# Will this change to a Trainium2 kernel pass its check?

The kernel runs 3 model parts in a row (internlm, longf, tinymoe) on the 8 cores of one Trainium2 chip. It is written with Tile and Bass and kept as a source tree under src/, which a build step joins into one file. The check builds it, runs it in the instruction-level simulator with the race detector on, and compares the outputs with a reference. The source before the change passes.

## The change

~~~diff
--- a/src/longf/plan.py
+++ b/src/longf/plan.py
@@ -38,7 +38,6 @@
         self.near_hidden = s.take("near_hidden", [P, HIDDEN_STEPS, NEAR], BF16, "crit2")
         self.near_midT = s.take("near_midT", [P, STEPS, NEAR], BF16, "crit2")
         self.near_parts = s.take("near_parts", [NEAR, WIDTH], BF16, "attn2-crit2")
-        self.near_rows = s.take("near_rows", [NEAR_OWN, WIDTH], BF16, "crit2")
         self.near_out_rows = s.take("near_out_rows", [NEAR, WIDTH], BF16, "attn2-crit2")
         s = k.area(D + 1536, D + 3520)
         self.near_owners = s.take("near_owners", [NEAR, NEAR_OWN], BF16, "attn2-out")
@@ -48,6 +47,7 @@
         self.scratch = s.ring("scratch2", [P, 24], F32, 2, "crit2-ffn2")
     def _own(self, k):
         s = k.area(FIRST, BIASES)
+        self.near_rows = s.take("near_rows", [NEAR_OWN, WIDTH], BF16, "crit2-out")
         self.own_out = s.take("own_out", [NEAR_OWN, WIDTH], BF16, "crit2-out")
         self.midT = s.take("mid2T", [P, STEPS, OWN], BF16, "ffn2")
         s = k.area(WEIGHTS2, WEIGHTS2 + 4608)
--- a/src/score.py
+++ b/src/score.py
@@ -91,16 +91,16 @@
     flip_rows(), weigh2(0), mark(2), load_small(), load_lift(0, 1, after=2), load_lift(1, after=2), q(0, 0), q(0, 1), raise_query(), near_out(4),
     near(1), far_out(3), near(2), far_out(2), near(3), near(4), near(5), near(6),
     turn_query(), merge_gains(), far_out(4), weigh2(1), wake(4),
-    near(7), far_out(1), near(8), mark_sent(3), flip2(3), project2(3), load_lower(0, after=3), load_lift(2), flip_heads2(3), near(9),
-    flip_query(), load_own(), score(0), begin_weights(0),
+    near(7), far_out(1), near(8), mark_sent(3), flip2(3), project2(3), load_lower(0, after=3), load_lift(2), flip_heads2(3),
+    flip_query(), load_own(), score(0),
 )
 TINYMOE = (
-    flip3(), keep3(), end_weights(0), links(1), flip_weights2(0), mix2(0), weigh2(2), flip_weights2(1), lift(0, 0), mix2(1),
-    lift(0, 1), flip_weights2(2), weigh2(3), mix2(2), flip_weights(0), lift(0, 2), lift(0, 3), flip_weights2(3), mix2(3), own(0), mix(0),
-    load_lower(1), load_lift(3),
-    load_lower(2), lift(1, 0), scales(), lift(1, 1), lift(1, 2), factors(), gate(0), lift(1, 3), gate(1),
-    spread_norm(0), spread_norm(1), lower(0), lift(2, 0), lift(2, 1), own(1), lift(2, 2), lift(2, 3), own(2),
-    mark_sent(6), load_lift(4, after=6), load_lower(3), load_lower(4), gate(2), lower(1), expert(3), own_lift(0), own_lift(1), own_lift(2),
+    flip3(), keep3(), begin_weights(0), links(1), flip_weights2(0), lift(0, 0), end_weights(0), lift(0, 1), mix2(0), weigh2(2), lift(0, 2),
+    flip_weights2(1), mix2(1), lift(0, 3), flip_weights(0), flip_weights2(2), weigh2(3), lift(1, 0), mix2(2), mix(0), scales(), lift(1, 1),
+    flip_weights2(3), lift(1, 2), mix2(3), own(0),
+    load_lower(1), load_lift(3), load_lower(2), factors(), gate(0), lift(1, 3), near(9), gate(1), spread_norm(0), spread_norm(1), lower(0),
+    lift(2, 0), lift(2, 1), own(1), lift(2, 2), lift(2, 3),
+    own(2), mark_sent(6), load_lift(4, after=6), load_lower(3), load_lower(4), gate(2), lower(1), expert(3), own_lift(0), own_lift(1), own_lift(2),
     own_lower(0), own_lower(1), own(3), own_lower(2), own_lower(3), own(4), far_out(0), near_out(0), send_far(),
     store_near(1, 2, 3, 4), store_far(), expert(4), own(5), lower(4), finish(0), own(6), finish(1), finish(2),
 )
~~~

## Review

The change moves near_rows to another area and reorders the score and TINYMOE steps. Which areas, tags and neighbours surround near_rows in src/longf/plan.py before the change?

~~~text
$ cat -n src/longf/plan.py | sed -n '1,80p'
1	from src.common.arena import D
2	from src.common.memory import BIASES, EARLY, FIRST, GATHERED, LATE, PARTS, WEIGHTS2, WORK, WORK_END, X_OWN
3	from src.common.types import BF16, CORES, F32, P
4	from src.longf.config import HALF, HEADS, HIDDEN_STEPS, NEAR, NEAR_OWN, NEAR_TILES, OWN, QKV, ROWS, STEPS, TILES, TOKENS, WIDTH
5	class Plan:
6	    def __init__(self, k):
7	        a = k.arena
8	        s = k.area(WEIGHTS2, X_OWN)
9	        self.w_qkv = s.take("w2_qkv", [P, STEPS, QKV], BF16, "load-attn2")
10	        self.w_o = s.take("w2_o", [P, STEPS, WIDTH], BF16, "load-ffn2")
11	        self.w_up = s.take("w2_up", [P, STEPS, HIDDEN_STEPS * P], BF16, "load-ffn2")
12	        self.w_down = s.take("w2_down", [P, HIDDEN_STEPS, WIDTH], BF16, "load-ffn2")
13	        s = k.area(BIASES, WORK)
14	        self.rows = s.take("rows", [ROWS, WIDTH], BF16, "load-ffn2")
15	        self.b_up = s.take("b_up", [HIDDEN_STEPS, P], BF16, "load-ffn2")
16	        self._attention(k)
17	        self._near(k)
18	        self._own(k)
19	    def _attention(self, k):
20	        s = k.area(EARLY, LATE)
21	        self.weights = s.ring("weights2", [P, 3, P], BF16, 4, "attn2-crit2")
22	        self.weightsT = s.ring("weights2T", [P, 3, P], BF16, 4, "attn2-crit2")
23	        self.small = s.ring("small2", [P, 4, HEADS], F32, 4, "attn2-crit2")
24	        self.qkv = s.take("qkv2", [P, TILES, QKV], BF16, "attn2-crit2")
25	        self.qkT = s.take("qk2T", [P, 2, TOKENS], BF16, "attn2-crit2")
26	        s = k.area(WORK, WORK_END - 1760)
27	        self.mix = s.take("mix2", [P, TOKENS], BF16, "attn2-ffn2")
28	        self.mix_all = s.take("mix2_all", [P, CORES, OWN], BF16, "attn2-ffn2")
29	        self.scored, self.weighted, self.flipped = {}, {}, {}
30	    def _near(self, k):
31	        s = k.area(LATE, LATE + 24_576)
32	        self.xT = s.ring("x2T", [P, STEPS, P], BF16, 2, "attn2-crit2")
33	        self.near_wide = s.ring("near_wide", [NEAR, WIDTH], BF16, 1, "crit2")
34	        self.near_mix = s.take("near_mix", [P, NEAR], BF16, "attn2-crit2")
35	        self.near_mix_all = s.take("near_mix_all", [P, CORES, NEAR], BF16, "attn2-crit2")
36	        self.near_mask = s.take("near_mask", [NEAR, NEAR_TILES * P], BF16, "attn2-crit2")
37	        self.picks = [s.take("pick", [P, NEAR], BF16, "attn2-crit2") for _ in range(2)]
38	        self.near_hidden = s.take("near_hidden", [P, HIDDEN_STEPS, NEAR], BF16, "crit2")
39	        self.near_midT = s.take("near_midT", [P, STEPS, NEAR], BF16, "crit2")
40	        self.near_parts = s.take("near_parts", [NEAR, WIDTH], BF16, "attn2-crit2")
41	        self.near_rows = s.take("near_rows", [NEAR_OWN, WIDTH], BF16, "crit2")
42	        self.near_out_rows = s.take("near_out_rows", [NEAR, WIDTH], BF16, "attn2-crit2")
43	        s = k.area(D + 1536, D + 3520)
44	        self.near_owners = s.take("near_owners", [NEAR, NEAR_OWN], BF16, "attn2-out")
45	        self.norms = s.take("norms", [P, 2, HALF], BF16, "attn2-ffn2")
46	        self.params = s.take("params", [P, 2 * STEPS + 1, 8], F32, "attn2-ffn2")
47	        s = k.area(WORK_END - 1760, WORK_END - 160)
48	        self.scratch = s.ring("scratch2", [P, 24], F32, 2, "crit2-ffn2")
49	    def _own(self, k):
50	        s = k.area(FIRST, BIASES)
51	        self.own_out = s.take("own_out", [NEAR_OWN, WIDTH], BF16, "crit2-out")
52	        self.midT = s.take("mid2T", [P, STEPS, OWN], BF16, "ffn2")
53	        s = k.area(WEIGHTS2, WEIGHTS2 + 4608)
54	        self.hidden = s.take("hidden2", [P, HIDDEN_STEPS, TOKENS], BF16, "ffn2-out")
55	        self.wide = s.take("wide2", [P, HALF], BF16, "ffn2-out")
56	        self.y = s.take("y2", [P, HALF], BF16, "ffn2-out")
57	        s = k.area(WEIGHTS2 + 4608, WEIGHTS2 + 13_824)
58	        self.part = s.take("part2", [P, TILES, WIDTH], BF16, "moe")
59	        s = k.area(GATHERED + 12_288, GATHERED + 20_480)
60	        self.midT_all = s.take("mid2T_all", [P, CORES, STEPS, OWN], BF16, "attn2-ffn2")
61	        self.x_own = s.take("x2_own", [P, HALF], BF16, "attn2-ffn2")
62	        s = k.area(PARTS, FIRST)
63	        self.parts = [s.take("parts2", [P, TILES // 2, WIDTH], BF16, "ffn2") for _ in range(TILES // 2)]
~~~

plan.py lines 31 to 63 showed near_rows as line 41 in the LATE area with tag crit2, own_out as line 51 in FIRST to BIASES with tag crit2-out, and mid2T beside it with tag ffn2. The area of near_rows moves to FIRST through BIASES in the changed plan.py. Which lines of src name near_rows, own_out and the constants FIRST and BIASES?

~~~text
$ grep -rnE 'near_rows|own_out|midT\b|FIRST|BIASES|crit2-out' src
src/schedule.py:169:            lambda: (output3.partial(k, p, self.sums), output3.scatter(self.link, p), output3.residual(k, p, self.two.own_out)),
src/internlm/plan.py:2:from src.common.memory import FIRST, GATHERED, WORK, WORK_END, X_OWN, Y_ALL
src/internlm/plan.py:16:        self.first_xT = a.sbuf("first_xT", [P, STEPS, P], BF16, FIRST, "attn1-attn2")
src/common/memory.py:7:FIRST = PARTS + 6144
src/common/memory.py:8:BIASES = FIRST + 4096
src/common/memory.py:9:WORK = BIASES + 1792
src/longf/tokens.py:4:from src.longf.config import FIRST_TILE, STEPS, TILES
src/longf/tokens.py:6:    return before.y_near[FIRST_TILE + j][:].rearrange("t r c -> t (r c)")
src/longf/config.py:17:FIRST_TILE = 1
src/longf/near.py:46:            scale_and_shift(k.nc, engine, plan.near_midT[:, s, :], bank[:, n, :], gain, bias)
src/longf/near.py:52:        pairs = [(plan.w_up[:, s, f * P : (f + 1) * P], plan.near_midT[:, s, :]) for s in range(STEPS)]
src/longf/near.py:60:        chain(k.nc, out[h][:, n * P : (n + 1) * P], [(plan.near_midT[:, s, :], k.consts.eighth[:])], start=False, stop=False)
src/longf/near.py:72:    norm_rows(k, plan, plan.near_rows[:], plan.near_sums)
src/longf/near.py:73:    rows.gather(link, plan.near_out_rows[:], plan.near_rows[:])
src/longf/near.py:75:    source = plan.near_rows
src/longf/near.py:80:            k.nc.vector.tensor_tensor(plan.own_out[:, half], source[:, half], bank[:], op)
src/longf/near.py:81:        source = plan.own_out
src/longf/plan.py:2:from src.common.memory import BIASES, EARLY, FIRST, GATHERED, LATE, PARTS, WEIGHTS2, WORK, WORK_END, X_OWN
src/longf/plan.py:13:        s = k.area(BIASES, WORK)
src/longf/plan.py:39:        self.near_midT = s.take("near_midT", [P, STEPS, NEAR], BF16, "crit2")
src/longf/plan.py:41:        self.near_rows = s.take("near_rows", [NEAR_OWN, WIDTH], BF16, "crit2")
src/longf/plan.py:50:        s = k.area(FIRST, BIASES)
src/longf/plan.py:51:        self.own_out = s.take("own_out", [NEAR_OWN, WIDTH], BF16, "crit2-out")
src/longf/plan.py:52:        self.midT = s.take("mid2T", [P, STEPS, OWN], BF16, "ffn2")
src/longf/plan.py:62:        s = k.area(PARTS, FIRST)
src/longf/own.py:39:        scale_and_shift(k.nc, ("dve", "act")[h], plan.midT[:, s, :], bank[:, b, h * OWN : (h + 1) * OWN], gain, bias)
src/longf/own.py:40:    link.gather(plan.midT_all[:], plan.midT[:], "R p s t -> S p R s t")
src/longf/own.py:66:            pair = (plan.midT[:, h * BLOCKS + b, :], k.consts.ident[:])
~~~

The grep showed FIRST to BIASES as 4096 bytes, also home of first_xT with tag attn1-attn2. Hazards so far: near_rows over own_out, mid2T or first_xT, and reordered steps. Which functions of near.py write and read near_rows?

~~~text
$ cat -n src/longf/near.py | sed -n '1,80p'
1	from src.common import rows
2	from src.common.consts import MASKED, keep
3	from src.common.evac import copy
4	from src.common.norms import row_stats, scale_and_shift, standardize
5	from src.common.pe import chain, cut, flip
6	from src.common.types import ALU, BF16, F32, FN, P
7	from src.longf.config import EPS, HALF, HIDDEN_STEPS, NEAR, NEAR_OWN, NORMS, ROW_DOWN, ROW_NORMS, ROW_O, ROWS, STEPS, WIDTH, WINDOW, WORKERS
8	from src.longf.params import norm_of
9	from src.longf.tokens import rows_of
10	HALVES = (slice(0, HALF), slice(HALF, WIDTH))
11	def constants(k, plan):
12	    nc = k.nc
13	    for n, pick in enumerate(plan.picks):
14	        nc.gpsimd.memset(pick[:], 1.0)
15	        keep(nc, pick[:], -2, ALU.is_equal, n * P - 1, 1, 0.0)
16	    nc.gpsimd.memset(plan.near_mask[:], 0.0)
17	    keep(nc, plan.near_mask[:], 1, ALU.is_ge, WINDOW - 1, -2, MASKED)
18	    keep(nc, plan.near_mask[:], -1, ALU.is_ge, WINDOW + 1, 2, MASKED)
19	    k.consts.spread_owners(plan.near_owners[:])
20	def half_tiles(k, name, count=NEAR):
21	    return [k.near.take(name, [count, HALF], F32) for _ in range(2)]
22	def wide_chain(k, out, pairs, start, stop, halves=(0, 1)):
23	    for h in halves:
24	        chain(k.nc, out[h][:], [(lhsT, rhs[:, HALVES[h]]) for lhsT, rhs in pairs], start=start, stop=stop)
25	def begin_projection(k, plan, before):
26	    out = plan.near_out = half_tiles(k, "near_out")
27	    bias = (k.consts.row(ROW_O, ROWS, NEAR), plan.rows[:])
28	    wide_chain(k, out, [bias, *((pick[:], rows_of(before, n)) for n, pick in enumerate(plan.picks))], True, False)
29	def end_projection(k, plan):
30	    wide_chain(k, plan.near_out, [(plan.near_mix_all[:, r, :], plan.w_o[:, r, :]) for r in range(WORKERS)], False, True)
31	def norm_rows(k, plan, out, sums):
32	    count, halves = out.shape[0], [t[:] for t in sums]
33	    scratch = plan.scratch.take()[:count]
34	    row_stats(k.nc, scratch[:, 12:14], halves, scratch[:, 0:12])
35	    standardize(k.nc, [out[:, half] for half in HALVES], halves, scratch[:, 12:14], EPS, scratch[:, 14:17], k.consts.half[:count, :])
36	def norm_mid(k, plan):
37	    plan.near_mid = plan.near_wide.take()
38	    norm_rows(k, plan, plan.near_mid[:], plan.near_out)
39	def flip_mid(k, plan):
40	    for h, engine in enumerate(("act", "dve")):
41	        bank = k.flips.take("flip", [P, STEPS // 2, NEAR], BF16)
42	        flip(k.nc, bank, cut(plan.near_mid[:, HALVES[h]]), k.consts.ident)
43	        for n in range(STEPS // 2):
44	            s = h * STEPS // 2 + n
45	            gain, bias = norm_of(plan, "a", s)
46	            scale_and_shift(k.nc, engine, plan.near_midT[:, s, :], bank[:, n, :], gain, bias)
47	def lift(k, plan):
48	    bank = k.sums.take("near_hidden", [P, HIDDEN_STEPS, NEAR], F32)
49	    ones = k.consts.ident[0:HIDDEN_STEPS, 0:HIDDEN_STEPS].unsqueeze(2).to_broadcast([HIDDEN_STEPS, HIDDEN_STEPS, NEAR])
50	    k.nc.tensor.matmul(bank[:], lhsT=plan.b_up[:], rhs=ones, start=True, stop=False)
51	    for f in range(HIDDEN_STEPS):
52	        pairs = [(plan.w_up[:, s, f * P : (f + 1) * P], plan.near_midT[:, s, :]) for s in range(STEPS)]
53	        chain(k.nc, bank[:, f, :], pairs, start=False, stop=f == HIDDEN_STEPS - 1)
54	    k.nc.scalar.activation(plan.near_hidden[:], bank[:], FN.Gelu_apprx_tanh)
55	def begin_lower(k, plan):
56	    out = plan.near_down = half_tiles(k, "near_down")
57	    wide_chain(k, out, [(k.consts.row(ROW_DOWN, ROWS, NEAR, k.consts.eighth), plan.rows[:])], True, False)
58	    for s in range(STEPS):
59	        h, n = divmod(s, STEPS // 2)
60	        chain(k.nc, out[h][:, n * P : (n + 1) * P], [(plan.near_midT[:, s, :], k.consts.eighth[:])], start=False, stop=False)
61	def lower(k, link, plan):
62	    pairs = [(plan.near_hidden[:, f, :], plan.w_down[:, f, :]) for f in range(HIDDEN_STEPS)]
63	    part = plan.near_wide.take()
64	    for h, engine in enumerate(("act", "dve")):
65	        wide_chain(k, plan.near_down, pairs, False, True, [h])
66	        copy(k.nc, engine, part[:, HALVES[h]], plan.near_down[h][:])
67	    rows.scatter(link, plan.near_parts[:], part[:])
68	def sum_parts(k, plan):
69	    plan.near_sums = half_tiles(k, "near_sum", NEAR_OWN)
70	    wide_chain(k, plan.near_sums, [(plan.near_owners[:], plan.near_parts[:])], True, True)
71	def norm_sums(k, link, plan):
72	    norm_rows(k, plan, plan.near_rows[:], plan.near_sums)
73	    rows.gather(link, plan.near_out_rows[:], plan.near_rows[:])
74	def keep_rows(k, plan):
75	    source = plan.near_rows
76	    for op, name in ((ALU.mult, "g_m"), (ALU.add, "b_m")):
77	        spread = half_tiles(k, "spread", NEAR_OWN)
78	        wide_chain(k, spread, [(k.consts.row(ROW_NORMS + NORMS.index(name), ROWS, NEAR_OWN), plan.rows[:])], True, True)
79	        for half, bank in zip(HALVES, spread):
80	            k.nc.vector.tensor_tensor(plan.own_out[:, half], source[:, half], bank[:], op)
~~~

near.py showed standardize (line 35, reached from line 72 through norm_rows) writing near_rows, rows.gather reading it at line 73, and a later vector read into own_out in keep_rows. Hazards: PSUM banks from k.near, and near_rows lifetime. Which step names lead to which functions in the first part of schedule.py?

~~~text
$ cat -n src/schedule.py | sed -n '1,80p'
1	from contextlib import ExitStack
2	from src import score
3	from src.common.exchange import exchange
4	from src.common.pe import keep_warm
5	from src.common.program import Program
6	from src.common.types import ENGINE, F32, P
7	from src.internlm import attention as attention1
8	from src.internlm import loads as loads1
9	from src.internlm import output as output1
10	from src.internlm import qkv as qkv1
11	from src.internlm import tokens as tokens1
12	from src.internlm.config import TILES as TILES1
13	from src.internlm.plan import Plan as Plan1
14	from src.longf import attention as attention2
15	from src.longf import loads as loads2
16	from src.longf import near, own
17	from src.longf import params as params2
18	from src.longf import qkv as qkv2
19	from src.longf import tokens as tokens2
20	from src.longf.plan import Plan as Plan2
21	from src.tinymoe import experts as experts3
22	from src.tinymoe import loads as loads3
23	from src.tinymoe import output as output3
24	from src.tinymoe import tokens as tokens3
25	from src.tinymoe.pipeline import Pipeline
26	from src.tinymoe.plan import Plan as Plan3
27	LATER_SENDS = 14
28	class Schedule:
29	    def __init__(self, k):
30	        self.k = k
31	        self.one, self.two, self.three = Plan1(k), Plan2(k), Plan3(k)
32	        self.links = ExitStack()
33	        self.link = self.mark = None
34	        self.steps = self.internlm() | self.longf() | self.tinymoe()
35	    def connect(self, outs, sends, stream=None, spare=0):
36	        self.links.close()
37	        self.link = self.links.enter_context(exchange(self.k.tc, outs, sends, stream, spare))
38	    def play(self, steps):
39	        for step in steps:
40	            self.mark = step.after
41	            self.steps[step.name](*step.numbers)
42	    def load(self, loads):
43	        self.k.stream.load(loads, self.mark)
44	    def begin(self):
45	        self.load(loads1.first_loads(self.k, self.one))
46	        self.core, self.pool_core = self.k.nc.sync.partition_id(), self.k.nc.gpsimd.partition_id()
47	        self.connect([t[:] for t in self.one.mix_all[1:-1] + [self.one.y_near[i] for i in (1, 2, 3)]], 2 * TILES1 - 4, spare=LATER_SENDS)
48	    def internlm(self):
49	        k, p = self.k, self.one
50	        def kv(i, c):
51	            if c == 0:
52	                qkv1.open_bank(k, p, i)
53	            qkv1.project(k, p, i, c, (1, 2), c == 0, (i, c) == (0, 1))
54	        def q(i, c):
55	            if (i, c) == (0, 0):
56	                qkv1.open_bank(k, p, i)
57	            qkv1.project(k, p, i, c, (0,), (i, c) == (0, 0), c == 1)
58	        return {
59	            "load_w_o": lambda: self.load(loads1.output_loads(k, p, self.pool_core)),
60	            "stats": lambda i: tokens1.statistics(k, p, i, self.pool_core),
61	            "square": lambda i, half: tokens1.square_half(k, p, i, half),
62	            "add_squares": lambda i: tokens1.add_squares(k, p, i, self.pool_core),
63	            "flip": lambda i: tokens1.flip_tokens(k, p, i),
64	            "spread_gain": lambda: tokens1.spread_gain(k, p),
65	            "scale": lambda i: tokens1.scale_tokens(k, p, i),
66	            "kv": kv,
67	            "q": q,
68	            "raise_heads": lambda i: qkv1.scale_heads(k, p, i),
69	            "raise_key": lambda: qkv1.scale_heads(k, p, 0, qkv1.KEY),
70	            "raise_query": lambda: qkv1.scale_heads(k, p, 0, qkv1.QUERY),
71	            "turn": lambda i: qkv1.turn_heads(k, p, i),
72	            "turn_key": lambda: qkv1.turn_heads(k, p, 0, qkv1.KEY),
73	            "turn_query": lambda: qkv1.turn_heads(k, p, 0, qkv1.QUERY),
74	            "flip_key": lambda: qkv1.flip_heads(k, p, 0, qkv1.KEY),
75	            "flip_query": lambda: qkv1.flip_heads(k, p, 0, qkv1.QUERY),
76	            "flip_heads": lambda i: qkv1.flip_heads(k, p, i),
77	            "weigh": lambda i: attention1.weigh(k, p, i),
78	            "begin_weights": lambda i: attention1.begin_weights(k, p, i),
79	            "end_weights": lambda i: attention1.end_weights(k, p, i),
80	            "flip_weights": lambda i, *engines: attention1.flip_weights(k, p, i, engines or ("dve", "act")),
~~~

In the second part of schedule.py, which function is near(9)?

~~~text
$ cat -n src/schedule.py | sed -n '81,160p'
81	            "score": lambda i: attention1.score_heads(k, p, i),
82	            "mix": lambda i: attention1.mix_values(k, self.link, p, i),
83	            "near_out": lambda i: output1.project_near(k, self.link, p, i),
84	            "far_out": lambda i: output1.project_far(k, p, i),
85	            "send_far": lambda: output1.send_far(self.link, p),
86	            "store_near": lambda *tiles: output1.store_near(k, p, tiles),
87	            "store_far": lambda: output1.store_far(k, self.link, p),
88	        }
89	    def longf(self):
90	        k, p = self.k, self.two
91	        def near_links():
92	            arrivals = (p.near_mix_all, p.near_parts, p.near_out_rows, self.one.mix_all[-1], self.one.y_near[4])
93	            self.connect([t[:] for t in arrivals], 5, "near")
94	        def last_links():
95	            arrivals = (p.mix_all, p.midT_all, *p.parts, self.three.parts, self.three.y_all, self.one.mix_all[0])
96	            self.connect([*(t[:] for t in arrivals), self.one.far[:, :, :]], 9, "last")
97	        group = attention2.near_group()
98	        tile = attention2.tile_group
99	        near_steps = (
100	            lambda: near.begin_projection(k, p, self.one),
101	            lambda: near.end_projection(k, p),
102	            lambda: near.norm_mid(k, p),
103	            lambda: near.flip_mid(k, p),
104	            lambda: near.lift(k, p),
105	            lambda: near.begin_lower(k, p),
106	            lambda: near.lower(k, self.link, p),
107	            lambda: near.sum_parts(k, p),
108	            lambda: near.norm_sums(k, self.link, p),
109	            lambda: near.keep_rows(k, p),
110	        )
111	        near_attention = (
112	            lambda: attention2.score_heads(k, p, group),
113	            lambda: attention2.soften(k, p, group),
114	            lambda: attention2.flip_weights(k, p, group),
115	            lambda: (attention2.mix_values(k, p, group, p.near_mix[:]), attention2.gather_near(self.link, p)),
116	        )
117	        own_steps = (
118	            lambda: attention2.scatter_own(self.link, p),
119	            lambda: own.project(k, p),
120	            lambda: own.gather_mid(k, self.link, p),
121	            lambda: own.scatter_parts(self.link, p, 0),
122	            lambda: own.scatter_parts(self.link, p, 1),
123	            lambda: own.finish(k, p),
124	            lambda: own.send(self.link, p),
125	        )
126	        return {
127	            "mark": lambda n: k.marks.pass_by(k.nc.tensor, n),
128	            "mark_sent": lambda n: k.marks.pass_by(k.nc.gpsimd, n),
129	            "hold_sends": lambda n: k.marks.hold_sends(n),
130	            "late_consts": lambda: k.consts.late(),
131	            "wake": lambda n: keep_warm(k.nc, k.flips.take("warm", [P, P], F32)[:], k.consts.ident[:], n),
132	            "warm": lambda n, bank=0: keep_warm(k.nc, k.arena.psum("warm", [P, 512], F32, bank)[:], p.w_o[:, 0, 0:512], 2 * n),
133	            "near_consts": lambda: near.constants(k, p),
134	            "flip_rows": lambda: params2.flip_rows(k, p),
135	            "spread_norm": lambda n: own.spread_norm(k, p, n),
136	            "flip2": lambda j: tokens2.flip_tokens(k, p, self.one, j),
137	            "project2": lambda j: qkv2.project(k, p, j),
138	            "flip_heads2": lambda j: qkv2.flip_heads(k, p, j),
139	            "links": lambda n: (near_links, last_links)[n](),
140	            "load_heads": lambda: self.load(loads2.head_loads(k, p, self.pool_core)),
141	            "load_biases": lambda: self.load(loads2.bias_loads(k, p, self.core)),
142	            "load_rows": lambda: self.load(loads2.row_loads(k, p)),
143	            "load_own": lambda: loads2.load_own_rows(k, p, self.one),
144	            "weigh2": lambda j: attention2.weigh(k, p, tile(j)),
145	            "flip_weights2": lambda j: attention2.flip_weights(k, p, tile(j)),
146	            "mix2": lambda j: attention2.mix_values(k, p, tile(j), attention2.owned(p, j)),
147	            "near_attend": lambda n: near_attention[n](),
148	            "near": lambda n: near_steps[n](),
149	            "own": lambda n: own_steps[n](),
150	            "own_lift": lambda f: own.lift(k, p, f),
151	            "own_lower": lambda j: [own.lower(k, p, j, h) for h in range(2)],
152	        }
153	    def tinymoe(self):
154	        k, p = self.k, self.three
155	        sums, hidden = {}, {}
156	        def lift(x, *quarters):
157	            for quarter in quarters or range(4):
158	                experts3.lift(k, p, x, quarter, sums.setdefault(x, []))
159	        def gate(x):
160	            hidden[x] = experts3.gate(k, p, x, sums[x])
~~~

schedule.py line 109 showed that near(9) is keep_rows. Hazards: area overlap and PSUM ring order. The grep printed src/common/memory.py with FIRST, BIASES and WORK. How does memory.py define the bounds of the areas?

~~~text
$ cat -n src/common/memory.py | sed -n '1,60p'
1	from src.common.arena import C, D, END
2	from src.common.program import CONSTANTS_END
3	WEIGHTS2 = CONSTANTS_END
4	X_OWN = WEIGHTS2 + 23_040
5	Y_ALL = X_OWN + 2560
6	PARTS = Y_ALL + 8192
7	FIRST = PARTS + 6144
8	BIASES = FIRST + 4096
9	WORK = BIASES + 1792
10	WORK_END = END
11	EARLY = C
12	LATE = C + 12_288
13	GATHERED = D + 8192
~~~

internlm plan line 16 puts first_xT at FIRST for attn1-attn2, so crit2 does not clash by tag. By the longf config, do near_rows, own_out and mid2T fit in the 4096 bytes?

~~~text
$ cat -n src/longf/config.py | sed -n '1,50p'
1	TOKENS = 512
2	WIDTH = 768
3	TILES = TOKENS // 128
4	HEAD = 64
5	HEADS = 2
6	WORKERS = 6
7	STEPS = WIDTH // 128
8	QKV = 3 * HEADS * HEAD
9	HIDDEN = 3072
10	HIDDEN_STEPS = HIDDEN // 8 // 128
11	OWN = TOKENS // 8
12	ROWS_A_TILE = OWN // TILES
13	HALF = WIDTH // 2
14	SCALE = 0.125
15	EPS = 1e-5
16	WINDOW = 128
17	FIRST_TILE = 1
18	NEAR = 96
19	NEAR_TILES = 3
20	NEAR_OWN = NEAR // 8
21	NORMS = ("g_a", "b_a", "g_m", "b_m")
22	ROW_QKV, ROW_O, ROW_DOWN, ROW_NORMS = 0, 1, 2, 3
23	ROWS = ROW_NORMS + len(NORMS)
~~~

The config gave WIDTH 768, NEAR_OWN 12 and OWN 64, so near_rows 1536, own_out 1536 and mid2T 768 bytes make 3840 of 4096. In the tinymoe plan, which memory do the expert weights use, and from which phase?

~~~text
$ cat -n src/tinymoe/plan.py | sed -n '1,60p'
1	from src.common.arena import A, B, C, D
2	from src.common.memory import GATHERED, WORK, WORK_END
3	from src.common.types import BF16, F32, P
4	from src.tinymoe.config import EXPERTS, HIDDEN, HIDDEN_STEPS, SOURCE_WIDTH, STEPS, TOKENS, WIDTH
5	MATRIX = 12_288
6	PLACES = (
7	    (A, "attn1-moe", A + 2 * MATRIX, "attn2-moe"),
8	    (B, "load-moe", B + 2 * MATRIX, "crit2-moe"),
9	    (C + MATRIX, "ffn2-moe", C, "moe"),
10	    (A, "moe2", A + 2 * MATRIX, "moe2"),
11	    (B, "moe2", B + 2 * MATRIX, "moe2"),
12	)
13	class Plan:
14	    def __init__(self, k):
15	        a = k.arena
16	        self.gate, self.up, self.down = [], [], []
17	        for lift, lift_life, lower, lower_life in PLACES:
18	            self.gate.append(a.sbuf("gate", [P, STEPS, HIDDEN], BF16, lift, lift_life))
19	            self.up.append(a.sbuf("up", [P, STEPS, HIDDEN], BF16, lift + MATRIX, lift_life))
20	            self.down.append(a.sbuf("down", [P, HIDDEN_STEPS, WIDTH], BF16, lower, lower_life))
21	        s = k.area(WORK + 2048, WORK_END - 1760)
22	        self.hT = s.take("hT", [P, STEPS, TOKENS], BF16, "moe-moe2")
23	        self.gated = s.ring("gated", [P, HIDDEN_STEPS, TOKENS], F32, 2, "moe-moe2")
24	        self.lifted = s.ring("lifted", [P, HIDDEN_STEPS, TOKENS], F32, 2, "moe-moe2")
25	        self.root = s.take("root3", [P, TOKENS], F32, "moe-moe2")
26	        self.factor = s.take("factor", [P, EXPERTS, TOKENS], F32, "moe-moe2")
27	        source = SOURCE_WIDTH // P
28	        d = k.area(D + 3520, GATHERED)
29	        self.scale = d.take("scale3", [TOKENS, 1], F32, "moe")
30	        self.high = d.take("high", [TOKENS, 1], BF16, "moe")
31	        self.low = d.take("low", [TOKENS, 1], F32, "moe")
32	        self.scales = d.take("scales", [TOKENS, 2, TOKENS], BF16, "moe")
33	        self.yT = d.take("yT", [P, source, TOKENS], BF16, "moe-moe2")
34	        self.squares = d.take("squares", [P, source, TOKENS], BF16, "moe")
35	        self.hidden = k.area(D, D + 1536).ring("hidden3", [P, HIDDEN_STEPS, TOKENS], BF16, 2, "moe-moe2")
36	        s = k.area(WORK_END - 160, WORK_END)
37	        self.gain_raw = s.take("gain3", [P, STEPS // 2, 2], BF16, "attn2-moe2")
38	        self.merged = s.take("merged", [P, 2, STEPS], F32, "attn2-moe2")
39	        self.gates = s.take("gates", [TOKENS, EXPERTS], BF16, "attn2-moe2")
40	        s = k.area(GATHERED + 4096, GATHERED + 12_288)
41	        self.parts = s.take("parts3", [TOKENS, WIDTH], BF16, "ffn2-out")
42	        self.y_all = s.take("y3_all", [TOKENS, WIDTH], BF16, "ffn2-out")
43	        self.part = a.sbuf("part3", [TOKENS, WIDTH], BF16, C, "moe2-out")
~~~

Open hazard: near(9) and lift on shared banks. memory.py takes CONSTANTS_END from src/common/program.py. Which PSUM banks do the pools near, flips, sums and the others own?

~~~text
$ cat -n src/common/program.py | sed -n '1,60p'
1	from src.common.arena import END, SMALL, Area, Arena, Banks
2	from src.common.consts import Consts
3	from src.common.order import Marks
4	from src.common.stream import Stream
5	CONSTANTS_END = SMALL + 1312
6	class Program:
7	    def __init__(self, tc, ins, outs, stack):
8	        self.tc, self.nc, self.ins, self.outs = tc, tc.nc, ins, outs
9	        self.arena = Arena(tc, stack)
10	        self.consts = Consts(self.nc, Area(self.arena, SMALL, CONSTANTS_END))
11	        self.marks = Marks(tc)
12	        self.stream = Stream(tc, self.marks)
13	        self.flips = Banks(self.arena, [0, 1])
14	        self.spread = Banks(self.arena, [2, 3, 4, 5])
15	        self.pairs = Banks(self.arena, [2, 3])
16	        self.wide = Banks(self.arena, [2, 3, 4, 5], width=2)
17	        self.turns = Banks(self.arena, [5, 4])
18	        self.mixes = Banks(self.arena, [5])
19	        self.heads = Banks(self.arena, [6, 7])
20	        self.outputs = Banks(self.arena, [7])
21	        self.far = Banks(self.arena, [6, 7])
22	        self.near = Banks(self.arena, [2, 3])
23	        self.scores = Banks(self.arena, [4, 5, 0, 1, 4, 5, 4, 5, 4, 5])
24	        self.sums = Banks(self.arena, [6, 7])
25	        self.lifts = Banks(self.arena, [2, 3, 4, 5])
26	        self.lone = Banks(self.arena, [0])
27	        self.own = Banks(self.arena, [0, 4, 5])
28	    def area(self, start=CONSTANTS_END, end=END):
29	        return Area(self.arena, start, end)
~~~

program.py lines 13 to 27 listed the bank rings: near and lifts share banks 2 and 3. schedule.py line 158 sends lift to experts3. Since lift interleaves with the attention, which banks do lift and gate use in experts.py?

~~~text
$ cat -n src/tinymoe/experts.py | sed -n '1,80p'
1	from src.common.pe import chain
2	from src.common.types import ALU, F32, FN, P
3	from src.tinymoe.config import BANK_COLUMNS, EXPERTS, HIDDEN_STEPS, STEPS, TOKENS, WIDTH
4	from src.tinymoe.tokens import ORDER
5	def lift_banks(k, count=2):
6	    return [k.lifts.take("lift", [P, HIDDEN_STEPS, TOKENS], F32) for _ in range(count)]
7	def lift_matrix(k, plan, w, bank, steps):
8	    for f in steps:
9	        last = chain(k.nc, bank[:, f, :], [(w[:, s, f * P : (f + 1) * P], plan.hT[:, s, :]) for s in ORDER])
10	    return last
11	def lift(k, plan, x, quarter, sums):
12	    which, half = divmod(quarter, 2)
13	    if half == 0:
14	        sums += lift_banks(k, 1)
15	    lift_matrix(k, plan, (plan.gate, plan.up)[which][x], sums[which], (2 * half, 2 * half + 1))
16	def gate(k, plan, x, sums):
17	    nc = k.nc
18	    gated, lifted, hidden = plan.gated.take(), plan.lifted.take(), plan.hidden.take()
19	    wide = [P, HIDDEN_STEPS, TOKENS]
20	    nc.vector.tensor_tensor(gated[:], sums[0][:], plan.root[:].unsqueeze(1).to_broadcast(wide), ALU.mult)
21	    nc.scalar.activation(gated[:], gated[:], FN.Silu)
22	    nc.vector.tensor_tensor(lifted[:], sums[1][:], plan.factor[:, x, :].unsqueeze(1).to_broadcast(wide), ALU.mult)
23	    nc.vector.tensor_tensor(hidden[:], gated[:], lifted[:], ALU.mult)
24	    return hidden
25	def lower(k, plan, x, hidden, sums):
26	    for c, bank in enumerate(sums):
27	        for f in range(HIDDEN_STEPS):
28	            columns = plan.down[x][:, f, c * BANK_COLUMNS : (c + 1) * BANK_COLUMNS]
29	            first, last = (x, f) == (0, 0), (x, f) == (EXPERTS - 1, HIDDEN_STEPS - 1)
30	            end = k.nc.tensor.matmul(bank[:], lhsT=hidden[:, f, :], rhs=columns, start=first, stop=last, skip_group_check=True)
31	    return end
32	def output_banks(k):
33	    return [k.arena.psum("down3", [TOKENS, BANK_COLUMNS], F32, bank) for bank in (1, 6, 7)][: WIDTH // BANK_COLUMNS]
~~~

Lifts fill banks 2 to 5 in order and gate(0) precedes the new near(9) on banks 2 and 3. Removing near_rows also moves near_out_rows down 1536 bytes. In src/tinymoe/tokens.py, what reads near_out_rows and the sums banks of scales and factors?

~~~text
$ cat -n src/tinymoe/tokens.py | sed -n '1,60p'
1	from src.common.norms import scale_and_shift
2	from src.common.pe import chain, flip
3	from src.common.types import ALU, BF16, F32, FN, P
4	from src.longf.config import NORMS, ROW_NORMS
5	from src.longf.params import norm_of, pair_columns
6	from src.tinymoe.config import EPS, EXPERTS, SOURCE_WIDTH, STEPS, TOKENS
7	SOURCE_STEPS = SOURCE_WIDTH // P
8	ORDER = [n + at for n in range(SOURCE_STEPS) for at in range(0, STEPS, SOURCE_STEPS)]
9	def merge_gains(k, plan, before):
10	    for which in range(2):
11	        row = ROW_NORMS + NORMS.index(("g_m", "b_m")[which])
12	        source = before.params[:, SOURCE_STEPS : 2 * SOURCE_STEPS, row]
13	        for at in range(0, STEPS, SOURCE_STEPS):
14	            gain = plan.gain_raw[:].rearrange("p s b -> p (s b)")[:, at : at + SOURCE_STEPS]
15	            k.nc.vector.tensor_tensor(plan.merged[:, which, at : at + SOURCE_STEPS], source, gain, ALU.mult)
16	def flip_tokens(k, plan, before):
17	    plan.banks = []
18	    for b in range(2):
19	        bank = k.flips.take("flip", [P, SOURCE_STEPS // 2, TOKENS], BF16)
20	        flip(k.nc, bank, [before.near_out_rows[:, pair_columns(n)] for n in range(b, SOURCE_STEPS, 2)], k.consts.ident)
21	        plan.banks.append(bank)
22	    for n in ORDER:
23	        gain, bias = (plan.merged[:, which, n : n + 1] for which in range(2))
24	        scale_and_shift(k.nc, ("dve", "act")[n % 2], plan.hT[:, n, :], plan.banks[n % 2][:, n % SOURCE_STEPS // 2, :], gain, bias)
25	def keep_tokens(k, plan, before):
26	    for n in range(SOURCE_STEPS):
27	        gain, bias = norm_of(before, "m", n, pairs=True)
28	        scale_and_shift(k.nc, ("dve", "act")[n % 2], plan.yT[:, n, :], plan.banks[n % 2][:, n // 2, :], gain, bias)
29	def scales(k, plan):
30	    nc = k.nc
31	    nc.scalar.activation(plan.squares[:], plan.yT[:], FN.Square)
32	    total = k.sums.take("squares", [TOKENS, 1], F32)
33	    chain(nc, total[:], [(plan.squares[:, n, :], k.consts.one[:]) for n in range(SOURCE_STEPS)])
34	    nc.vector.tensor_scalar(plan.scale[:], total[:], scalar1=1.0 / SOURCE_WIDTH, scalar2=EPS, op0=ALU.mult, op1=ALU.add)
35	    nc.gpsimd.tensor_tensor(plan.scale[:], plan.scale[:], k.consts.half[:TOKENS, :], ALU.pow)
36	    nc.vector.tensor_copy(plan.high[:], plan.scale[:])
37	    nc.vector.tensor_tensor(plan.low[:], plan.scale[:], plan.high[:], ALU.subtract)
38	    for n, part in enumerate((plan.high, plan.low)):
39	        nc.vector.tensor_scalar_mul(plan.scales[:, n, :], k.consts.ident[:TOKENS, :TOKENS], part[:])
40	def factors(k, plan):
41	    nc = k.nc
42	    both = [plan.scales[:, n, :] for n in range(2)]
43	    root = k.sums.take("root", [P, TOKENS], F32)
44	    chain(nc, root[:], [(k.consts.one[:TOKENS, :].to_broadcast([TOKENS, P]), scale) for scale in both])
45	    nc.vector.tensor_copy(plan.root[:], root[:])
46	    factor = k.sums.take("factor", [P, EXPERTS, TOKENS], F32)
47	    for x in range(EXPERTS):
48	        chain(nc, factor[:, x, :], [(plan.gates[:, x : x + 1].to_broadcast([TOKENS, P]), scale) for scale in both])
49	    nc.vector.tensor_copy(plan.factor[:], factor[:])
~~~

tokens.py showed flip_tokens reading near_out_rows, and scales and factors reading their own sums banks on vector. The expert 2 gate matrix at C+12288 now overlaps near_out_rows, and load_lift(2) stands ahead of flip3 in the step list. In which order and on which queue does src/tinymoe/loads.py put the expert 2 loads of gate and up?

~~~text
$ cat -n src/tinymoe/loads.py | sed -n '1,50p'
1	from src.common.stream import Load
2	from src.common.types import P
3	PIECES = 2
4	def small_loads(k, plan):
5	    yield Load(plan.gates, plan.gates[:], k.ins["tinymoe_gates"][:, :])
6	    yield Load(plan.gain_raw, plan.gain_raw[:], k.ins["tinymoe_g_m"][:].rearrange("(s p b) -> p s b", p=P, b=2), "gpsimd")
7	def pieces(tile, out, src):
8	    size = out.shape[1] // PIECES
9	    for c in range(PIECES):
10	        rows = slice(c * size, (c + 1) * size)
11	        yield Load(tile, out[:, rows, :], src[:, rows, :])
12	def lift_loads(k, plan, x, which):
13	    for name, tile in [(("gate", plan.gate[x]), ("up", plan.up[x]))[n] for n in which]:
14	        src = k.ins[f"tinymoe_w_{name}"][x, :, :].rearrange("(s p b) n -> p s (b n)", p=P, b=2)
15	        yield from pieces(tile, tile[:].rearrange("p (s b) n -> p s (b n)", b=2), src)
16	def lower_loads(k, plan, x):
17	    tile = plan.down[x]
18	    yield from pieces(tile, tile[:], k.ins["tinymoe_w_down"][x, :, :].rearrange("(s p) n -> p s n", p=P))
~~~

loads3 puts expert 2 gate before up on sync. rows.gather and collective internals were not opened and stay open at low weight. Does the changed kernel pass the check?

## Verdict

1. near_rows moves to FIRST, and near(9), begin_weights(0), end_weights(0), lifts and mix(0) are reordered. near_rows 1536, own_out 1536 and mid2T 768 bytes make 3840 of 4096. first_xT there ends by phase attn2; q(0, 1) precedes near(8), the first write of near_rows.
2. near_out_rows drops from LATE+12288 to LATE+10752, so it leaves expert 2's up matrix for its gate matrix. Formerly up waited for flip3 on sync; now gate, just ahead in that queue, waits for it. load_own still follows both, so no new cycle is seen.
3. PSUM: lifts(0) take banks 2 and 3. lift(1, 0) takes bank 4. near(9) takes 2 and 3 after gate(0), before lift(2, 0). scales and factors empty their sums banks themselves.
4. Sends: mix(0) and own(0) swap. Collective internals were not read and stay open. The weightiest risk, step 2, likely comes out harmless.

Forecast: passes.

## The check

~~~text
tile_stack_internlm_longf_tinymoe.py: 40 modules, 1576 lines
Relative error of output 0 in the simulator: 3.709e-03
Relative error of output 1 in the simulator: 6.801e-03
Relative error of output 2 in the simulator: 7.846e-03
1 passed
~~~

## What the pass rests on

The changed kernel passed, with largest relative error 7.846e-03. The collective internals left open did not make it fail, though the pass does not say why. Is the place of near(9) behind gate(0), with both on banks 2 and 3, what keeps the vector and tensor engines out of a cycle of waits?

In src/score.py gate(0) stands ahead of near(9). lift(0) fills banks 2 and 3, and gate(0) reads them on vector (experts.py lines 20 and 22). keep_rows in near.py takes the same banks for its spread tiles and reads them on vector at line 80. With near(9) ahead of gate(0), its first matmul waits for the read in gate(0) of the lift tile on bank 2, which stands on vector behind the reads of keep_rows, and those wait for that matmul. If each engine keeps to the written order here, Tile's scheduler should refuse the kernel as a deadlock.

~~~diff
--- a/src/score.py
+++ b/src/score.py
@@ -98,7 +98,7 @@
     flip3(), keep3(), begin_weights(0), links(1), flip_weights2(0), lift(0, 0), end_weights(0), lift(0, 1), mix2(0), weigh2(2), lift(0, 2),
     flip_weights2(1), mix2(1), lift(0, 3), flip_weights(0), flip_weights2(2), weigh2(3), lift(1, 0), mix2(2), mix(0), scales(), lift(1, 1),
     flip_weights2(3), lift(1, 2), mix2(3), own(0),
-    load_lower(1), load_lift(3), load_lower(2), factors(), gate(0), lift(1, 3), near(9), gate(1), spread_norm(0), spread_norm(1), lower(0),
+    load_lower(1), load_lift(3), load_lower(2), factors(), near(9), gate(0), lift(1, 3), gate(1), spread_norm(0), spread_norm(1), lower(0),
     lift(2, 0), lift(2, 1), own(1), lift(2, 2), lift(2, 3),
     own(2), mark_sent(6), load_lift(4, after=6), load_lower(3), load_lower(4), gate(2), lower(1), expert(3), own_lift(0), own_lift(1), own_lift(2),
     own_lower(0), own_lower(1), own(3), own_lower(2), own_lower(3), own(4), far_out(0), near_out(0), send_far(),
~~~

Likely a deadlock at the build: Tile's scheduler should report the near(9) spread matmul waiting for the release of a lift bank that gate(0) still has to read on vector, behind keep_rows.

~~~text
tile_stack_internlm_longf_tinymoe.py: 40 modules, 1576 lines
E   concourse.bass_interp.DeadlockException: Deadlock detected!
E   Tile up_91_203 (needed by I-4767, InstRemoteWaitInc from src/common/stream.py:19) is waiting for a slot of tag 'up_91' (without tag= or offset=, a tile's tag is its name) of pool 'arena' (bufs=1); live tiles on the bytes of that tag's free slots: up_82_194.
E   Tile spread_321_2984 (needed by I-2986, InstMatmult from src/common/pe.py:6) is waiting for a slot of tag 'spread_321' (without tag= or offset=, a tile's tag is its name) of pool 'banks' (bufs=1); live tiles on the bytes of that tag's free slots: lift_283_2637.
E   If tiles on the same bytes must be live at the same time, give one of them other bytes, for example with offset= or a larger ring window.
Core 0 deadlocked waiting for tile slot up_91_203 (space=SB, bytes=1572864, tag=Some("up_91_arena_97")) in I-4767
Core 0 deadlocked waiting for tile slot spread_321_2984 (space=PSUM, bytes=262144, tag=Some("spread_321_banks_100")) in I-2986
(cores stuck: [0]; every core's waits and its program are in check.log)
1 failed
~~~

## Why

In src/score.py, near(9) follows gate(0) in the version that passed. lift(0) fills banks 2 and 3, which program.py gives to both the lifts and near rings; gate(0) reads them on vector, and keep_rows, called by near(9), then takes them for its spread tiles. With near(9) moved directly ahead of gate(0), Tile's scheduler refused the build: a matmul waited for the slot of spread_321, on bytes of the live tile lift_283. The vector side of the cycle is read from the step order, not printed. The runs do not isolate the moves of near_rows and near_out_rows or the swap of mix(0) and own(0). In these versions near(9) failed between the lift(0) steps and gate(0), and held ahead of those lifts before the change and behind gate(0) in the version that passed.

Read before the verdict: src/longf/plan.py:1-80, src/longf/near.py:1-80, src/schedule.py:1-80, src/schedule.py:81-160, src/common/memory.py:1-60, src/longf/config.py:1-50, src/tinymoe/plan.py:1-60, src/common/program.py:1-60, src/tinymoe/experts.py:1-80, src/tinymoe/tokens.py:1-60, src/tinymoe/loads.py:1-50.
